# Will this change to a Trainium2 kernel pass its check?

The kernel runs 3 model parts in a row (bertl, olmo1, exaone) on the 8 cores of one Trainium2 chip. It is written with Tile and Bass and kept as a source tree under src/, which a build step joins into one file. The check builds it, runs it in the instruction-level simulator with the race detector on, and compares the outputs with a reference. The source before the change passes.

## The change

~~~diff
--- a/src/bertl/plan.py
+++ b/src/bertl/plan.py
@@ -14,7 +14,7 @@
     rows += [("b_wo", 147 * KB, (P, 1024), BF, "start", "b_out")]
     for i, n in enumerate(SPREAD):
         rows += [(f"b_{n}A", (183 + i) * KB, (P, 512), BF, "b_attend", "b_close"), (f"b_{n}B", 15 * KB + 512 * i, (P, 256), BF, "b_attend", "o_out")]
-    rows += [("b_vecA", 3 * KB, (2, 6, 512), BF, "start", "b_close"), ("b_vecB", 9 * KB, (4, 6, 256), BF, "start", "o_out")]
+    rows += [("b_vecA", 3 * KB, (2, 6, 512), BF, "start", "b_close"), ("b_vecB", 12 * KB, (4, 6, 256), BF, "start", "o_out")]
     rows += [("b_xo", 189 * KB, (96, 1024), BF, "start", "b_out")]
     rows += [(f"b_b{n}", 192 * KB + 32 * i, (P, 4 if n == "up" else 1), F32, "start", "b_down") for i, n in enumerate(("q", "k", "up"))]
     rows += [("b_bv", 192 * KB + 256, (P, P), BF, "start", "b_attend")]
@@ -33,6 +33,6 @@
         width = 512 if n == "A" else 256
         rows += [(f"b_x1t{n}", at, (P, width), BF, "b_out", "b_up"), (f"b_xg{n}", to * KB, (P, 8, width), BF, "b_out", "b_down")]
     for i, n in enumerate((*pieces("A"), *pieces("B"))):
-        rows += [(f"b_{x}{n}", (at + 2 * i) * KB, (P, 1024), BF, "b_attend", "o_out" if n in pieces("B") else "b_close") for x, at in (("s", 69), ("g", 81))]
+        rows += [(f"b_{x}{n}", (at + 2 * i) * KB, (P, 1024), BF, "b_attend", last) for x, at, last in (("s", 69, "o_enter"), ("g", 81, "o_out" if n in pieces("B") else "b_close"))]
     return rows
 
--- a/src/common/softmax.py
+++ b/src/common/softmax.py
@@ -40,9 +40,10 @@
         nc.vector.wait_ge(self.exped.sem, 2 * u + 2)
         with nc.allow_low_precision(reason="operand of a matmul with the identity"):
             self.recip.up(nc.vector.reciprocal(self.inv[:, u, :], self.sm[:, u % 2, 2:4]))
-    def turn(self, u):
+    def turn(self, u, wait=True):
         nc, m = self.k.nc, self.width(u)
-        nc.tensor.wait_ge(self.exped.sem, 2 * u + 2)
+        if wait:
+            nc.tensor.wait_ge(self.exped.sem, 2 * u + 2)
         if u >= 2:
             nc.tensor.wait_ge(*self.copied_at(u - 2))
         bank = self.tbank[u % len(self.tbank)][:].bitcast(BF)
--- a/src/exaone/keys.py
+++ b/src/exaone/keys.py
@@ -1,6 +1,6 @@
 from src.common.base import BF, P
 from src.common.order import end
-def run(k, lo, hi):
+def run(k, lo, hi, by_act=False):
     nc, t = k.nc, k.t
     flipped, by_ve, by_ac, freed = k.pe[0], k.ve[0], k.ac[0], {}
     banks = [k.bank[i] for i in (3, 0, 1, 2)]
@@ -14,7 +14,7 @@
                 ins = nc.tensor.transpose(bank[:, i * P : (i + 1) * P], src, t["ident"][:])
             made = flipped.up(ins)
             out = t[f"e_kT{u // 2}"][:, 2 * (u % 2) : 2 * (u % 2) + 2, :].rearrange("p b s -> p (b s)")
-            engine, copy, by = (nc.scalar, nc.scalar.copy, by_ac) if u % 2 else (nc.vector, nc.vector.tensor_copy, by_ve)
+            engine, copy, by = (nc.scalar, nc.scalar.copy, by_ac) if by_act or u % 2 else (nc.vector, nc.vector.tensor_copy, by_ve)
             engine.wait_ge(flipped.sem, made)
             freed[u] = by.sem, by.up(copy(out, bank))
             end(ends, by, t[f"e_kT{u // 2}"], banks[u % 4])
--- a/src/olmo1/attend.py
+++ b/src/olmo1/attend.py
@@ -12,7 +12,8 @@
         ins = nc.tensor.matmul(to[:, lo:m], t["ident"][:], t["causal"][:], start=False, stop=True)
     soft.scored.up(ins)
 def mix(k, soft, u, i, po, count):
-    k.nc.tensor.wait_ge(*soft.copied_at(u))
+    if soft:
+        k.nc.tensor.wait_ge(*soft.copied_at(u))
     for h in range(2):
         for j in range(i + 1):
             ins = k.nc.tensor.matmul(po[:, h, i % 2 * P : i % 2 * P + P], k.t["o_v"][:, j, h * P : (h + 1) * P], k.t["o_pT"][:, i % 2, h, j * P : (j + 1) * P], start=j == 0, stop=j == i, skip_group_check=True)
@@ -43,7 +44,6 @@
         nc.tensor.wait_ge(turned.sem, 6)
         score(k, soft, 0, 0)
         score(k, soft, 1, 1)
-        made.up(qkv.project(k, 1, 1, bank[5]))
         soft.turn(0)
         mix(k, soft, 0, 0, po, mixed)
         nc.tensor.wait_ge(*soft.copied_at(0))
@@ -55,9 +55,6 @@
                 ins = soft.spread(ro[:, h, u * P : (u + 1) * P], u, h)
         mixed.up(ins)
         mix(k, soft, 1, 1, po, mixed)
-        for v in range(2):
-            ins = qkv.values(k, 1, v, bank[7])
-        made.up(ins)
         for h in range(2):
             nc.vector.wait_ge(raw.sem, 3 + 2 * h)
             if h:
@@ -82,7 +79,7 @@
         soft.expo(1)
         nc.scalar.wait_ge(mixed.sem, 2)
         kept.up(nc.scalar.copy(t["o_r"][:], ro))
-        end(ends, made, t["o_ng"], *(t[f"o_raw{n}"] for n in "qkv"), t["swap"], bank[3], bank[5], bank[7])
+        end(ends, made, t["o_ng"], *(t[f"o_raw{n}"] for n in "qkv"), t["swap"], bank[3])
         end(ends, mixed, t["o_qk0"], t["o_qk1"], t["o_v"], t["o_p"], t["o_pT"], t["o_inv"], t["ident"], t["causal"])
         end(ends, soft.exped, *bank[0:2], t["o_sm"])
         end(ends, soft.copied, bank[4])
@@ -90,6 +87,14 @@
         end(ends, kept, bank[2])
         end(ends, turned, t["o_rope"], t["o_cst"])
         end(ends, scaled, t["o_mixT0"], t["o_r"], bank[6])
+def rest(k):
+    t, made = k.t, k.pe[3]
+    with k.section("o_rest") as ends:
+        made.up(qkv.project(k, 1, 1, k.bank[5]))
+        for v in range(2):
+            ins = qkv.values(k, 1, v, k.bank[7])
+        made.up(ins)
+        end(ends, made, t["o_ng"], *(t[f"o_raw{n}"] for n in "qkv"), k.bank[5], k.bank[7])
 def second(k):
     nc, t, bank = k.nc, k.t, k.bank
     made, raw, turned = k.pe[3], k.ac[3], k.ve[4]
@@ -107,38 +112,49 @@
         end(ends, made, t["swap"])
         end(ends, raw, t["o_v"], bank[7])
         end(ends, turned, t["o_rope"], t["o_cst"], t["o_qk0"], t["o_qk1"], bank[3], bank[5])
-def unit(k, i):
-    nc, t, bank = k.nc, k.t, k.bank
-    a, b, to = ((0, 1, 4), (3, 5, 7))[i - 2]
-    scores = [bank[j][:, 0 : (i + 1) * P].unsqueeze(1) for j in (a, b)]
-    last = i == 3
-    soft = Softmax(k, lambda u: (i + 1) * P, lambda u: scores, [bank[to]], t["o_p"], t["o_sm"], t["o_inv"][:, i - 2 : i - 1, :])
-    mixed, kept, scaled = k.pe[2], k.ac[1], k.ve[3]
-    po, ro = (bank[j][:].rearrange("p (h c) -> p h c", h=2) for j in (6, 2))
-    with k.section(f"o_unit{i}") as ends:
-        score(k, soft, 0, i)
-        soft.best(0)
-        soft.expo(0)
-        soft.inverse(0)
-        soft.turn(0)
-        copy(k, soft, 0, i)
-        if last:
-            nc.tensor.wait_ge(soft.recip.sem, 1)
-            for h in range(2):
-                for u in range(2):
-                    ins = k.nc.tensor.matmul(ro[:, h, u * P : (u + 1) * P], t["o_inv"][:, u, h : h + 1].to_broadcast([P, P]), t["ident"][:], start=True, stop=True, skip_group_check=True)
-            mixed.up(ins)
-            nc.scalar.wait_ge(mixed.sem, 1)
-            kept.up(nc.scalar.copy(t["o_r"][:], ro))
-            end(ends, kept, bank[2])
-        mix(k, soft, 0, i, po, mixed)
-        end(ends, mixed, t["o_qk0"], t["o_qk1"], t["o_v"], t["o_p"], t["o_pT"], t["ident"], t["causal"], *([t["o_inv"]] if last else [bank[6]]))
-        end(ends, soft.exped, bank[a], bank[b], t["o_sm"])
-        end(ends, soft.copied, bank[to])
-        end(ends, soft.recip, t["o_sm"], t["o_inv"])
-        if last:
-            nc.vector.wait_ge(kept.sem, 1)
-            nc.vector.wait_ge(mixed.sem, 2)
-            scale(k, 1, po, scaled)
-            end(ends, scaled, t["o_mixT1"], t["o_r"], bank[6])
+class Late:
+    def __init__(self, k, i):
+        self.k, self.i = k, i
+        self.a, self.b, self.to = ((0, 1, 4), (3, 5, 7))[i - 2]
+        scores = [k.bank[j][:, 0 : (i + 1) * P].unsqueeze(1) for j in (self.a, self.b)]
+        self.soft = Softmax(k, lambda u: (i + 1) * P, lambda u: scores, [k.bank[self.to]], k.t["o_p"], k.t["o_sm"], k.t["o_inv"][:, i - 2 : i - 1, :])
+        self.po, self.ro = (k.bank[j][:].rearrange("p (h c) -> p h c", h=2) for j in (6, 2))
+    def score(self):
+        k, t, soft = self.k, self.k.t, self.soft
+        with k.section(f"o_score{self.i}") as ends:
+            score(k, soft, 0, self.i)
+            soft.best(0)
+            soft.expo(0)
+            soft.inverse(0)
+            end(ends, soft.scored, t["o_qk0"], t["o_qk1"], t["ident"], t["causal"])
+            end(ends, soft.exped, k.bank[self.a], k.bank[self.b], t["o_p"], t["o_sm"])
+            end(ends, soft.recip, t["o_sm"], t["o_inv"])
+    def turn(self):
+        k, t, soft = self.k, self.k.t, self.soft
+        with k.section(f"o_turn{self.i}") as ends:
+            soft.turn(0, wait=False)
+            copy(k, soft, 0, self.i)
+            end(ends, soft.flipped, t["o_p"], t["ident"])
+            end(ends, soft.copied, t["o_pT"], k.bank[self.to])
+    def mix(self):
+        k, t, nc = self.k, self.k.t, self.k.nc
+        mixed, kept, scaled = k.pe[2], k.ac[1], k.ve[3]
+        last = self.i == 3
+        with k.section(f"o_mix{self.i}") as ends:
+            if last:
+                for h in range(2):
+                    for u in range(2):
+                        ins = nc.tensor.matmul(self.ro[:, h, u * P : (u + 1) * P], t["o_inv"][:, u, h : h + 1].to_broadcast([P, P]), t["ident"][:], start=True, stop=True, skip_group_check=True)
+                mixed.up(ins)
+                nc.scalar.wait_ge(mixed.sem, 1)
+                kept.up(nc.scalar.copy(t["o_r"][:], self.ro))
+                end(ends, kept, k.bank[2])
+                end(ends, mixed, t["o_inv"], t["ident"])
+            mix(k, None, 0, self.i, self.po, mixed)
+            end(ends, mixed, t["o_v"], t["o_pT"], k.bank[6])
+            if last:
+                nc.vector.wait_ge(kept.sem, 1)
+                nc.vector.wait_ge(mixed.sem, 2)
+                scale(k, 1, self.po, scaled)
+                end(ends, scaled, t["o_mixT1"], t["o_r"], k.bank[6])
 
--- a/src/olmo1/ffn.py
+++ b/src/olmo1/ffn.py
@@ -21,18 +21,18 @@
             acted.up(nc.scalar.activation(t["o_sgA"][:, j, :], k.bank[j % 4][:, 0:256], ACT.Silu))
         end(ends, made, *(t[f"o_wg{i}"] for i in range(8)), t["o_hgA"])
         end(ends, acted, t["o_sgA"], *(k.bank[j % 4] for j in range(lo, min(hi, lo + 4))))
-def ups(k, name):
+def ups(k, lo, hi):
     nc, t = k.nc, k.t
     made, done = k.pe[0], k.ve[0]
-    with k.section(f"o_ups{name}") as ends:
-        for j in range(8):
-            if j >= 4:
-                nc.tensor.wait_ge(done.sem, j - 3)
-            made.up(project(k, name, "u", j, k.bank[j % 4]))
-            nc.vector.wait_ge(made.sem, j + 1)
+    with k.section(f"o_ups{lo}") as ends:
+        for j in range(lo, hi):
+            if j >= lo + 4:
+                nc.tensor.wait_ge(done.sem, j - lo - 3)
+            made.up(project(k, "A", "u", j, k.bank[j % 4]))
+            nc.vector.wait_ge(made.sem, j - lo + 1)
             done.up(nc.vector.tensor_tensor(by_piece(t["o_hid"][:, j, :], 2), by_core(k.bank[j % 4][:, 0:256], 2), by_core(t["o_sgA"][:, j, :], 2), ALU.mult))
-        end(ends, made, t[f"o_hg{name}"], *(t[f"o_wu{i}"] for i in range(8)))
-        end(ends, done, t["o_sgA"], t["o_hid"], *k.bank[0:4])
+        end(ends, made, t["o_hgA"], *(t[f"o_wu{i}"] for i in range(8)))
+        end(ends, done, t["o_sgA"], t["o_hid"], *(k.bank[j % 4] for j in range(lo, min(hi, lo + 4))))
 def gate_up(k, name, lo, hi):
     nc, t = k.nc, k.t
     made = {"g": k.pe[0], "u": k.pe[1]}
--- a/src/olmo1/plan.py
+++ b/src/olmo1/plan.py
@@ -1,14 +1,14 @@
 from src.common.arena import KB
 from src.common.base import BF, F32, P
 def table():
-    rows = [(f"o_raw{n}", (131 + 8 * i) * KB, (P, 16, 256), BF, "b_up" if i else "b_out", "o_qkv") for i, n in enumerate("qkv")]
+    rows = [(f"o_raw{n}", at * KB, (P, 16, 256), BF, first, "o_qkv") for n, at, first in (("q", 155, "start"), ("k", 139, "b_up"), ("v", 147, "b_up"))]
     rows += [("o_fold", 163 * KB, (P, 4, 256), F32, "b_out", "b_down")]
-    rows += [(f"o_cs{i}", (12 + i) * KB, (P, 4, P), BF, "start", "o_enter") for i in range(2)]
-    rows += [("vec_a", 14 * KB, (P, 4, 4), BF, "start", "b_flip"), ("cols", 205 * KB + 512, (P, 16), F32, "b_flip", "b_down")]
+    rows += [(f"o_cs{i}", (9 + i) * KB, (P, 4, P), BF, "start", "o_enter") for i in range(2)]
+    rows += [("vec_a", 11 * KB, (P, 4, 4), BF, "start", "b_flip"), ("cols", 205 * KB + 512, (P, 16), F32, "b_flip", "b_down")]
     rows += [("o_cst", 194 * KB, (P, 2, 512), BF, "o_enter", "o_qkv")]
     rows += [("o_n0", 96 * KB, (P, 512), BF, "b_close", "o_enter"), ("o_nt", 97 * KB, (P, 512), BF, "b_close", "o_enter")]
     rows += [("o_ng", 175 * KB, (P, 8, 512), BF, "o_enter", "o_qkv")]
-    rows += [("o_rope", 3 * KB, (P, 4, 2, 256), BF, "o_qkv", "o_attend")]
+    rows += [("o_rope", 77 * KB, (P, 4, 2, 256), BF, "o_qkv", "o_attend")]
     rows += [(f"o_qk{h}", (188 + 2 * h) * KB, (P, 2, 512), BF, "o_qkv", "o_attend") for h in range(2)]
     rows += [("o_v", 192 * KB, (P, 4, 256), BF, "o_qkv", "o_attend")]
     rows += [("o_p", 184 * KB, (P, 2, 2, 512), BF, "o_attend", "o_attend"), ("o_pT", 163 * KB, (P, 2, 2, 512), BF, "o_attend", "o_attend")]
@@ -16,12 +16,12 @@
     rows += [("o_r", 201 * KB, (P, 2, 256), BF, "o_attend", "o_attend")]
     rows += [("o_sm", 205 * KB + 704, (P, 2, 4), F32, "o_attend", "o_attend"), ("o_inv", 205 * KB + 736, (P, 2, 2), BF, "o_attend", "o_attend")]
     rows += [("o_st0", 205 * KB + 768, (P, 12), F32, "b_close", "o_enter")]
-    rows += [("o_wo", 155 * KB, (P, 2, 2048), BF, "b_out", "o_out")]
-    for n, x, at in (("A", "s", (135, 139)), ("A", "g", (81, 85)), ("B", "s", (131, 151)), ("B", "g", (69, 73))):
+    rows += [("o_wo", 131 * KB, (P, 2, 2048), BF, "b_out", "o_out")]
+    for n, x, at in (("A", "s", (123, 127)), ("A", "g", (81, 85)), ("B", "s", (147, 151)), ("B", "g", (69, 73))):
         rows += [(f"o_{x}{n}{h}", at[h] * KB, (P, 2048), BF, "o_attend", "o_out") for h in range(2)]
     rows += [(f"o_wg{i}", (35 + 4 * i) * KB, (P, 2, 1024), BF, "o_qkv", "o_upB") for i in range(8)]
     rows += [(f"o_wu{i}", (67 + 4 * i) * KB, (P, 2, 1024), BF, "o_ffnA", "o_upB") for i in range(8)]
-    rows += [(f"o_wd{j}", (99 + 4 * j) * KB, (P, 2048), BF, "b_out", "o_downB") for j in range(8)]
+    rows += [(f"o_wd{j}", (99 + 4 * j) * KB, (P, 2048), BF, "o_out" if j < 6 else "o_ffnA", "o_downB") for j in range(8)]
     rows += [("o_gm", 183 * KB, (P, 512), BF, "o_attend", "o_out"), ("o_vec", 200 * KB, (4, 512), BF, "o_qkv", "o_out"), ("o_hid", 131 * KB, (P, 8, 256), BF, "o_ffnA", "o_downB")]
     rows += [("o_u", 196 * KB, (P, 512), F32, "o_out", "e_keys")]
     rows += [("o_sgA", 163 * KB, (P, 8, 256), BF, "o_ffnA", "o_ffnA")]
--- a/src/schedule.py
+++ b/src/schedule.py
@@ -31,7 +31,7 @@
     e_qkv.tables(k)
     b_loads.hidden(k, gate=(k.pe[2], 3))
     b_loads.own(k)
-    e_loads.past(k, "k", 0, 2)
+    o_loads.projections(k, "q")
     bridge(k, 7, 14)
     b_flip.run(k)
     out, got = ({n: [t[f"b_{x}{p}"] for p in pieces(n)] for n in "AB"} for x in "sg")
@@ -44,8 +44,7 @@
         o_tables.columns(k)
         b_out.spread(k, ("g_a", "b_a"))
         b_out.residual(k)
-        o_loads.projections(k, "q", gate=(k.pe[0], 1))
-        bridge(k, 5, 4)
+        bridge(k, 5, 8)
         b_out.add(k, "A")
         b_out.norm(k, "A", A)
         b_out.add(k, "B")
@@ -58,7 +57,6 @@
     o_fold.run(k, "q")
     bridge(k, 3, 6)
     o_loads.projections(k, "kv", gate=(k.pe[1], 1))
-    o_loads.output(k)
     with meeting(k, [*got["A"], *got["B"], t["o_ng"]], sems=4) as m:
         b_ffn.up(k, "A")
         for i in (0, 2):
@@ -66,8 +64,7 @@
             scatter(m, i // 2, got["A"][i : i + 2], out["A"][i : i + 2])
         b_ffn.up(k, "B")
         o_fold.run(k, "k")
-        e_loads.past(k, "k", 2, 4, gate=(k.pe[3], 1))
-        o_loads.hidden(k, "g", (0, 1))
+        o_loads.output(k, gate=(k.pe[3], 1))
         b_close.run(k, "A")
         b_ffn.down(k, "B", 0, 1)
         o_enter.norm(k)
@@ -78,47 +75,60 @@
     o_fold.run(k, "v")
     o_tables.run(k)
     o_enter.residual(k)
-    bridge(k, 7, 16)
+    bridge(k, 7, 24)
 def olmo1(k):
     t = k.t
     o_loads.gain(k)
-    o_loads.hidden(k, "g", range(2, 8), gate=(k.pe[3], 1))
+    e_loads.past(k, "k", 0, 4, gate=(k.pe[3], 1))
+    o_loads.hidden(k, "g", range(6))
     out, got = ({n: [t[f"o_{x}{n}{h}"] for h in range(2)] for n in "AB"} for x in "sg")
+    late = {i: o_attend.Late(k, i) for i in (2, 3)}
     with meeting(k, [*got["A"], *got["B"], t["o_hgA"]], sems=3) as m:
         o_attend.first(k)
         o_out.project(k, "A")
         scatter(m, 0, got["A"], out["A"])
+        o_attend.rest(k)
+        e_keys.run(k, 0, 2)
         o_attend.second(k)
-        o_attend.unit(k, 2)
+        e_keys.run(k, 2, 4)
+        late[2].score()
         o_out.spread(k)
-        o_loads.down(k, 0, 2, gate=(k.pe[1], 1))
+        o_loads.hidden(k, "g", (6, 7), gate=(k.pe[1], 1))
+        o_loads.down(k, 0, 1)
         o_out.add(k, "A")
         o_out.norm(k, "A")
         o_out.flip(k, "A")
         gather(m, 2, t["o_hgA"][:], t["o_htA"][:])
-        o_attend.unit(k, 3)
+        late[2].turn()
+        b_close.run(k, "B")
+        e_keys.run(k, 4, 6)
+        late[2].mix()
+        e_keys.run(k, 6, 8)
+        late[3].score()
+        o_ffn.gates(k, 0, 1)
+        late[3].turn()
+        o_ffn.gates(k, 1, 2)
+        late[3].mix()
+        o_ffn.gates(k, 2, 3)
         o_out.project(k, "B")
         scatter(m, 1, got["B"], out["B"])
     y0 = {n: k.nc.dram_tensor(f"y0{n}", [8, 128, g.width], BF) for n, g in GROUPS}
-    b_close.run(k, "B")
-    e_keys.run(k, 0, 8)
+    o_ffn.gates(k, 3, 7)
     e_attend.clear(k)
-    o_ffn.gates(k, 0, 3)
     o_out.add(k, "B")
     o_loads.hidden(k, "u", range(8))
-    o_loads.down(k, 2, 8)
+    o_loads.down(k, 1, 8)
     e_loads.queries(k)
     e_loads.past(k, "v", 0, 4)
     with meeting(k, [t["o_hgB"], *y0.values()]) as m:
-        o_ffn.gates(k, 3, 4)
+        o_ffn.gates(k, 7, 8)
         o_out.norm(k, "B")
-        o_ffn.gates(k, 4, 6)
+        o_ffn.ups(k, 0, 2)
         o_out.flip(k, "B")
-        o_ffn.gates(k, 6, 8)
         gather(m, 0, t["o_hgB"][:], t["o_htB"][:])
         for i, n in enumerate("AB"):
             gather(m, 1 + i, y0[n][:, :, :], t[f"b_y0{n}"][:])
-    o_ffn.ups(k, "A")
+        o_ffn.ups(k, 2, 8)
     store_y0(k, y0)
 def shares_of(k, name):
     return ([[k.t[f"o_d{x}{name}{h}{i}"] for h in range(2)] for i in range(3)] for x in "sg")
~~~

## Review

No result has been printed yet; the change moves tiles in two plan files and splits the attention of olmo1 into sections. What does src/schedule.py order before the change?

~~~text
$ cat -n src/schedule.py | sed -n '1,80p'
1	from src.bertl import attend as b_attend, close as b_close, ffn as b_ffn, flip as b_flip, loads as b_loads, out as b_out
2	from src.bertl import plan as b_plan
3	from src.bertl.config import A, B, GROUPS, pieces
4	from src.common import consts
5	from src.common.base import BF
6	from src.common.exchange import gather, gather_rows, meeting, scatter
7	from src.common.first import Stores
8	from src.common.warm import bridge
9	from src.exaone import attend as e_attend, ffn as e_ffn, keys as e_keys, loads as e_loads, out as e_out
10	from src.exaone import plan as e_plan, qkv as e_qkv
11	from src.olmo1 import attend as o_attend, close as o_close, enter as o_enter, ffn as o_ffn, fold as o_fold, loads as o_loads, out as o_out
12	from src.olmo1 import plan as o_plan, qkv as o_qkv, tables as o_tables
13	from src.olmo1.config import PARTS
14	LIFE = ["start", "b_flip", "b_qkv", "b_attend", "b_out", "b_up", "b_down", "b_close", "o_enter", "o_qkv", "o_attend", "o_out", "e_keys"]
15	LIFE += ["o_ffnA", "o_closeA", "e_qkv", "e_attend", "e_flip", "e_mix", "e_out", "e_norm", "e_ffn", "e_close", "o_upB", "o_downB", "o_closeB", "end"]
16	def place(k, arena):
17	    for table in (consts.table("start", "end"), b_plan.table(), o_plan.table(), e_plan.table()):
18	        arena.place(table, LIFE)
19	def run(k):
20	    bertl(k)
21	    olmo1(k)
22	    group_b(k)
23	def bertl(k):
24	    t = k.t
25	    b_loads.first(k)
26	    k.stores = Stores(k)
27	    consts.make(k.nc, t)
28	    b_loads.vectors(k)
29	    o_loads.first(k)
30	    e_loads.first(k)
31	    e_qkv.tables(k)
32	    b_loads.hidden(k, gate=(k.pe[2], 3))
33	    b_loads.own(k)
34	    e_loads.past(k, "k", 0, 2)
35	    bridge(k, 7, 14)
36	    b_flip.run(k)
37	    out, got = ({n: [t[f"b_{x}{p}"] for p in pieces(n)] for n in "AB"} for x in "sg")
38	    with meeting(k, [*got["A"], *got["B"], t["b_xgA"], t["b_xgB"]], sems=4) as m:
39	        b_attend.run(k)
40	        b_out.project(k, "A")
41	        scatter(m, 0, got["A"], out["A"])
42	        b_out.project(k, "B")
43	        scatter(m, 1, got["B"], out["B"])
44	        o_tables.columns(k)
45	        b_out.spread(k, ("g_a", "b_a"))
46	        b_out.residual(k)
47	        o_loads.projections(k, "q", gate=(k.pe[0], 1))
48	        bridge(k, 5, 4)
49	        b_out.add(k, "A")
50	        b_out.norm(k, "A", A)
51	        b_out.add(k, "B")
52	        b_out.flip(k, "A", A)
53	        gather(m, 2, t["b_xgA"][:], t["b_x1tA"][:])
54	        b_out.norm(k, "B", B)
55	        b_out.flip(k, "B", B)
56	        gather(m, 3, t["b_xgB"][:], t["b_x1tB"][:])
57	    b_out.spread(k, ("g_m", "b_m"))
58	    o_fold.run(k, "q")
59	    bridge(k, 3, 6)
60	    o_loads.projections(k, "kv", gate=(k.pe[1], 1))
61	    o_loads.output(k)
62	    with meeting(k, [*got["A"], *got["B"], t["o_ng"]], sems=4) as m:
63	        b_ffn.up(k, "A")
64	        for i in (0, 2):
65	            b_ffn.down(k, "A", i, i + 2)
66	            scatter(m, i // 2, got["A"][i : i + 2], out["A"][i : i + 2])
67	        b_ffn.up(k, "B")
68	        o_fold.run(k, "k")
69	        e_loads.past(k, "k", 2, 4, gate=(k.pe[3], 1))
70	        o_loads.hidden(k, "g", (0, 1))
71	        b_close.run(k, "A")
72	        b_ffn.down(k, "B", 0, 1)
73	        o_enter.norm(k)
74	        b_ffn.down(k, "B", 1, 2)
75	        o_enter.flip(k)
76	        gather(m, 3, t["o_ng"][:], t["o_nt"][:])
77	        scatter(m, 2, got["B"], out["B"])
78	    o_fold.run(k, "v")
79	    o_tables.run(k)
80	    o_enter.residual(k)
~~~

The order of bertl is known from line 23 on; the life stages are at lines 14 and 15. The placement rule in src/common/arena.py decides whether overlapping rows are refused. In the change e_keys and o_ffn.gates(k, 0, 1) to o_ffn.gates(k, 2, 3) now run inside the first olmo1 meeting. Which rule places rows, and does a stage overlap get refused or only shared?

~~~text
$ cat -n src/common/arena.py | sed -n '1,23p'
1	from src.common.base import BF, F32, P
2	KB = 1024
3	SIZE = 207 * KB
4	class Arena:
5	    def __init__(self, k, stack):
6	        self.k, nc = k, k.nc
7	        stack.enter_context(nc.sbuf_tensor("arena", [P, SIZE // 4], F32))
8	        self.base, self.placed = nc.sbuf_base - SIZE, []
9	        k.bank = [nc.alloc_psum_tensor(f"bank{i}", [P, 512], F32) for i in range(8)]
10	    def place(self, table, life):
11	        for name, at, shape, dtype, first, last in table:
12	            size = (2 if dtype == BF else 4) * _product(shape[1:])
13	            a, b = life.index(first), life.index(last)
14	            assert at % 32 == 0 and at + size <= SIZE and a <= b, name
15	            for other, lo, hi, c, d in self.placed:
16	                assert at >= hi or at + size <= lo or a > d or b < c, f"{name} meets {other}"
17	            self.placed.append((name, at, at + size, a, b))
18	            self.k.t[name] = self.k.nc.alloc_sbuf_tensor_at(name, list(shape), dtype, offset=self.base + at)
19	def _product(shape):
20	    n = 1
21	    for s in shape:
22	        n *= s
23	    return n
~~~

Lines 15 to 16 of src/common/arena.py refuse two rows whose bytes meet while their inclusive stages meet; a use of a tile outside the stages its row states is not seen there. Which rows does src/olmo1/plan.py hold?

~~~text
$ cat -n src/olmo1/plan.py | sed -n '1,43p'
1	from src.common.arena import KB
2	from src.common.base import BF, F32, P
3	def table():
4	    rows = [(f"o_raw{n}", (131 + 8 * i) * KB, (P, 16, 256), BF, "b_up" if i else "b_out", "o_qkv") for i, n in enumerate("qkv")]
5	    rows += [("o_fold", 163 * KB, (P, 4, 256), F32, "b_out", "b_down")]
6	    rows += [(f"o_cs{i}", (12 + i) * KB, (P, 4, P), BF, "start", "o_enter") for i in range(2)]
7	    rows += [("vec_a", 14 * KB, (P, 4, 4), BF, "start", "b_flip"), ("cols", 205 * KB + 512, (P, 16), F32, "b_flip", "b_down")]
8	    rows += [("o_cst", 194 * KB, (P, 2, 512), BF, "o_enter", "o_qkv")]
9	    rows += [("o_n0", 96 * KB, (P, 512), BF, "b_close", "o_enter"), ("o_nt", 97 * KB, (P, 512), BF, "b_close", "o_enter")]
10	    rows += [("o_ng", 175 * KB, (P, 8, 512), BF, "o_enter", "o_qkv")]
11	    rows += [("o_rope", 3 * KB, (P, 4, 2, 256), BF, "o_qkv", "o_attend")]
12	    rows += [(f"o_qk{h}", (188 + 2 * h) * KB, (P, 2, 512), BF, "o_qkv", "o_attend") for h in range(2)]
13	    rows += [("o_v", 192 * KB, (P, 4, 256), BF, "o_qkv", "o_attend")]
14	    rows += [("o_p", 184 * KB, (P, 2, 2, 512), BF, "o_attend", "o_attend"), ("o_pT", 163 * KB, (P, 2, 2, 512), BF, "o_attend", "o_attend")]
15	    rows += [(f"o_mixT{i}", (198 + i) * KB, (P, 2, 256), BF, "o_attend", "o_out") for i in range(2)]
16	    rows += [("o_r", 201 * KB, (P, 2, 256), BF, "o_attend", "o_attend")]
17	    rows += [("o_sm", 205 * KB + 704, (P, 2, 4), F32, "o_attend", "o_attend"), ("o_inv", 205 * KB + 736, (P, 2, 2), BF, "o_attend", "o_attend")]
18	    rows += [("o_st0", 205 * KB + 768, (P, 12), F32, "b_close", "o_enter")]
19	    rows += [("o_wo", 155 * KB, (P, 2, 2048), BF, "b_out", "o_out")]
20	    for n, x, at in (("A", "s", (135, 139)), ("A", "g", (81, 85)), ("B", "s", (131, 151)), ("B", "g", (69, 73))):
21	        rows += [(f"o_{x}{n}{h}", at[h] * KB, (P, 2048), BF, "o_attend", "o_out") for h in range(2)]
22	    rows += [(f"o_wg{i}", (35 + 4 * i) * KB, (P, 2, 1024), BF, "o_qkv", "o_upB") for i in range(8)]
23	    rows += [(f"o_wu{i}", (67 + 4 * i) * KB, (P, 2, 1024), BF, "o_ffnA", "o_upB") for i in range(8)]
24	    rows += [(f"o_wd{j}", (99 + 4 * j) * KB, (P, 2048), BF, "b_out", "o_downB") for j in range(8)]
25	    rows += [("o_gm", 183 * KB, (P, 512), BF, "o_attend", "o_out"), ("o_vec", 200 * KB, (4, 512), BF, "o_qkv", "o_out"), ("o_hid", 131 * KB, (P, 8, 256), BF, "o_ffnA", "o_downB")]
26	    rows += [("o_u", 196 * KB, (P, 512), F32, "o_out", "e_keys")]
27	    rows += [("o_sgA", 163 * KB, (P, 8, 256), BF, "o_ffnA", "o_ffnA")]
28	    rows += [("o_sg", 163 * KB, (P, 2, 256), BF, "o_closeA", "o_upB")]
29	    for i, n in enumerate("AB"):
30	        rows += [
31	            (f"o_yd{n}", (202 + i) * KB, (P, 512), BF, "o_enter", "o_out"),
32	            (f"o_x1{n}", (175 + 2 * i) * KB, (P, 512), F32, "o_out", "o_close" + n),
33	            (f"o_h2{n}", (179 + i) * KB, (P, 512), BF, "o_out", "o_ffnA"),
34	            (f"o_ht{n}", (181 + i) * KB, (P, 512), BF, "o_out", "o_ffnA"),
35	            (f"o_hg{n}", (184 if i else 167) * KB, (P, 8, 512), BF, "e_keys" if i else "o_out", "o_upB" if i else "o_ffnA"),
36	            (f"o_st{n}", 205 * KB + 832 + 64 * i, (P, 12), F32, "o_out", "o_out"),
37	        ]
38	    rows += [("o_y1A", 164 * KB, (P, 512), BF, "o_closeA", "end"), ("o_allA", 51 * KB, (P, 8, 512), BF, "o_downB", "end")]
39	    for i in range(3):
40	        rows += [(f"o_allB{i}", (59 + 8 * i) * KB, (P, 8, 512), BF, "o_downB", "end"), (f"o_y1B{i}", (83 + i) * KB, (P, 512), BF, "o_downB", "end")]
41	        for n, first, last in (("A", "o_ffnA", "o_closeA"), ("B", "o_downB", "o_closeB")):
42	            rows += [(f"o_d{x}{n}{h}{i}", (base + 4 * h + (0, 2, 3)[i]) * KB, (P, 512 if i else 1024), BF, first, last) for x, base in (("s", 135), ("g", 143)) for h in range(2)]
43	    return rows
~~~

Which rows does src/bertl/plan.py hold, at which offsets and until which stage?

~~~text
$ cat -n src/bertl/plan.py | sed -n '1,37p'
1	from src.bertl.config import GROUPS, SPREAD, pieces
2	from src.common.arena import KB
3	from src.common.base import BF, F32, P
4	def table():
5	    rows = [(f"b_x{i}", (99 + 2 * i) * KB, (P, 1024), BF, "start", "b_flip") for i in range(6)]
6	    rows += [(f"b_xt{b}", (111 + 6 * b) * KB, (P, 8, 384), BF, "b_flip", "b_attend") for b in range(2)]
7	    rows += [(f"b_w{n}", (123 + 2 * i) * KB, (P, 8, P), BF, "start", "b_attend") for i, n in enumerate("qkv")]
8	    for b in range(2):
9	        rows += [(f"b_{n}t{b}", 129 * KB + 768 * (2 * i + b), (P, 384), BF, "b_qkv", "b_attend") for i, n in enumerate("qk")]
10	        rows += [(f"b_v{b}", 132 * KB + 768 * b, (P, 3, P), BF, "b_qkv", "b_attend")]
11	        rows += [(f"b_r{b}", 145 * KB + 512 + 768 * b, (P, 384), BF, "b_attend", "b_attend")]
12	        rows += [(f"b_pT{b}", 136 * KB + 512 + 4608 * b, (P, 2, 3, 384), BF, "b_attend", "b_attend")]
13	    rows += [("b_p", 133 * KB + 512, (P, 2, 2, 384), BF, "b_attend", "b_attend"), ("b_sm", 192 * KB + 512, (P, 2, 4), F32, "b_attend", "b_attend"), ("b_inv", 192 * KB + 544, (P, 6, 2), BF, "b_attend", "b_attend")]
14	    rows += [("b_wo", 147 * KB, (P, 1024), BF, "start", "b_out")]
15	    for i, n in enumerate(SPREAD):
16	        rows += [(f"b_{n}A", (183 + i) * KB, (P, 512), BF, "b_attend", "b_close"), (f"b_{n}B", 15 * KB + 512 * i, (P, 256), BF, "b_attend", "o_out")]
17	    rows += [("b_vecA", 3 * KB, (2, 6, 512), BF, "start", "b_close"), ("b_vecB", 9 * KB, (4, 6, 256), BF, "start", "o_out")]
18	    rows += [("b_xo", 189 * KB, (96, 1024), BF, "start", "b_out")]
19	    rows += [(f"b_b{n}", 192 * KB + 32 * i, (P, 4 if n == "up" else 1), F32, "start", "b_down") for i, n in enumerate(("q", "k", "up"))]
20	    rows += [("b_bv", 192 * KB + 256, (P, P), BF, "start", "b_attend")]
21	    rows += [("b_mixT", 199 * KB + 512, (P, 6, P), BF, "b_attend", "b_out")]
22	    rows += [("b_wup", 35 * KB, (P, 8, 512), BF, "start", "b_down"), ("b_wdn", 43 * KB, (P, 4, 1024), BF, "start", "o_enter")]
23	    for n, g in GROUPS:
24	        a = n == "A"
25	        rows += [
26	            (f"b_z{n}", (195 if a else 17) * KB, (P, g.width), F32, "b_out", "b_close" if a else "o_out"),
27	            (f"b_hid{n}", (63 if a else 67) * KB, (P, 4, 8 * g.tok), BF, "b_up", "b_down" if a else "o_enter"),
28	            (f"b_x1{n}", 93 * KB + (0 if a else 1024), (P, g.width), BF, "b_out", "o_out"),
29	            (f"b_st{n}", 98 * KB + (0 if a else 64), (P, 12), F32, "b_out", "o_out"),
30	            (f"b_y0{n}", 204 * KB + (0 if a else 1024), (P, g.width), BF, "b_close", "o_out"),
31	        ]
32	    for n, at, to in (("A", 94 * KB + 512, 51), ("B", 95 * KB + 512, 59)):
33	        width = 512 if n == "A" else 256
34	        rows += [(f"b_x1t{n}", at, (P, width), BF, "b_out", "b_up"), (f"b_xg{n}", to * KB, (P, 8, width), BF, "b_out", "b_down")]
35	    for i, n in enumerate((*pieces("A"), *pieces("B"))):
36	        rows += [(f"b_{x}{n}", (at + 2 * i) * KB, (P, 1024), BF, "b_attend", "o_out" if n in pieces("B") else "b_close") for x, at in (("s", 69), ("g", 81))]
37	    return rows
~~~

Which rows does src/exaone/plan.py hold, at which offsets and until which stage?

~~~text
$ cat -n src/exaone/plan.py | sed -n '1,24p'
1	from src.common.arena import KB
2	from src.common.base import BF, F32, P
3	def table():
4	    rows = [("e_g", 2048, (P, 64), BF, "start", "b_flip"), ("e_cs", 2176, (P, 2, 32), BF, "start", "b_flip"), ("e_tab", 206 * KB + 512, (P, 2, 64), F32, "start", "e_qkv")]
5	    rows += [(f"e_kp{i}", (19 + 4 * i) * KB, (P, 4, 8, 64), BF, "b_up", "e_keys") for i in range(4)]
6	    rows += [(f"e_kT{i}", (3 + 4 * i) * KB, (P, 4, 512), BF, "e_keys", "e_attend") for i in range(4)]
7	    rows += [(f"e_vp{i}", (19 + 4 * i) * KB, (P, 4, 8, 64), BF, "o_ffnA", "e_mix") for i in range(4)]
8	    rows += [(f"e_w{n}", at * KB, (P, 16, m), BF, "o_ffnA", "e_qkv") for n, at, m in (("q", 151, 256), ("k", 159, 64), ("v", 161, 64))]
9	    rows += [(f"e_wo{i}", (192 + 4 * i) * KB, (P, 2048), BF, "o_ffnA", "e_out") for i in range(2)]
10	    rows += [("e_wg", 135 * KB, (P, 16, 512), BF, "e_qkv", "e_ffn"), *((f"e_wu{i}", (151 + 4 * i if i < 3 else 19) * KB, (P, 4, 512), BF, "e_attend" if i < 3 else "e_out", "e_ffn") for i in range(4))]
11	    rows += [(f"e_wd{i}", (3 + 4 * i) * KB, (P, 2048), BF, "e_flip", "e_close") for i in range(4)]
12	    rows += [("e_xr", 167 * KB, (P, 4, 512), BF, "o_closeA", "e_qkv"), ("e_parts0", 171 * KB, (P, 4, 512), BF, "o_closeA", "e_norm"), ("e_parts1", 167 * KB, (P, 4, 512), BF, "e_ffn", "e_close")]
13	    rows += [("e_x1", 175 * KB, (P, 512), F32, "e_qkv", "e_close"), ("e_y", 179 * KB, (P, 512), F32, "e_out", "e_close"), ("e_part", 181 * KB, (P, 512), BF, "e_out", "e_close")]
14	    rows += [(f"e_g{n}", (182 + i) * KB, (P, 512), BF, "o_closeA", "e_close") for i, n in enumerate("am")]
15	    rows += [("e_qb", 200 * KB, (P, 16, 32), BF, "o_ffnA", "e_attend"), ("e_xT", 201 * KB, (P, 17, 16), BF, "o_ffnA", "e_qkv")]
16	    rows += [("e_mT", 201 * KB + 544, (P, 2, 32), BF, "o_ffnA", "e_out"), ("e_hid", 201 * KB + 672, (P, 4, 32), BF, "o_ffnA", "e_close")]
17	    rows += [("e_kn", 201 * KB + 928, (P, 16), BF, "e_attend", "e_attend"), ("e_rs", 201 * KB + 960, (P, 2), F32, "e_qkv", "e_qkv")]
18	    rows += [("e_u", 202 * KB, (P, 2, 64), F32, "e_qkv", "e_qkv"), ("e_v", 202 * KB + 512, (P, 2, 64), F32, "e_qkv", "e_qkv"), ("e_qd", 203 * KB, (P, 2, 2, 64), BF, "e_qkv", "e_attend")]
19	    rows += [("e_vn", 203 * KB + 512, (16, 64), BF, "e_qkv", "e_mix"), ("e_sm", 203 * KB + 640, (P, 8), F32, "e_attend", "e_mix"), ("e_pnm", 203 * KB + 672, (P, 16), BF, "e_attend", "e_flip")]
20	    rows += [("e_pn", 203 * KB + 704, (16, P), BF, "e_flip", "e_mix"), *((f"e_p{i}", (204 - 39 * i) * KB, (P, 4, P), BF, "e_attend", "e_flip") for i in range(2))]
21	    rows += [("e_pT", 179 * KB, (P, 2, 4, P), BF, "e_flip", "e_mix"), ("e_m", 181 * KB, (P, 256), BF, "e_mix", "e_mix")]
22	    rows += [("e_xb", 165 * KB, (P, 512), BF, "e_out", "e_close"), ("e_x1h", 166 * KB, (P, 256), BF, "e_norm", "e_ffn")]
23	    rows += [("e_sg", 166 * KB + 512, (P, 4, 16), BF, "e_ffn", "e_ffn"), ("e_ss", 166 * KB + 640, (P, 2), F32, "e_out", "e_close")]
24	    return rows
~~~

The plan gives e_kT0 to e_kT3 at 3, 7, 11 and 15 KB from stage e_keys on, and o_rope now lies at 77 KB where b_s pieces lie. Stages of the plan do not order anything at run time by themselves. How does src/common/order.py order sections that name tiles?

~~~text
$ cat -n src/common/order.py | sed -n '1,31p'
1	from contextlib import contextmanager
2	class Count:
3	    def __init__(self, tc, name):
4	        self.sem, self.n, self.past = tc.alloc_semaphore(name), 0, 0
5	    def up(self, ins, by=1):
6	        ins.then_inc(self.sem, by)
7	        self.n += by
8	        return self.n
9	class Kit:
10	    def __init__(self, tc, ins, outs):
11	        self.tc, self.nc, self.ins, self.outs = tc, tc.nc, ins, outs
12	        for name, n in (("pe", 4), ("ac", 4), ("ve", 5), ("po", 3)):
13	            setattr(self, name, [Count(tc, f"{name}{i}") for i in range(n)])
14	        self.counts = [*self.pe, *self.ac, *self.ve, *self.po]
15	        self.t = {}
16	    @contextmanager
17	    def section(self, name):
18	        for c in self.counts:
19	            c.past, c.n = c.past + c.n, 0
20	        ends, done = [], {}
21	        with self.tc.tile_critical(name=name, done=done):
22	            yield ends
23	            for c in self.counts:
24	                if c.n:
25	                    done[c.sem, c.n] = []
26	            for c, n, tensors in ends:
27	                done.setdefault((c.sem, n), []).extend(x[:] for x in tensors)
28	def end(ends, count, *tensors, at=None):
29	    ends.append((count, count.n if at is None else at, tensors))
30	def after(engine, count):
31	    engine.wait_ge(count.sem, count.n)
~~~

The sections o_score, o_turn and o_mix split one section; their tile ends matter. What does src/olmo1/attend.py hold before the change?

~~~text
$ cat -n src/olmo1/attend.py | sed -n '1,80p'
1	from src.common.base import ACT, ALU, P
2	from src.common.order import after, end
3	from src.common.shares import by_core, by_piece
4	from src.common.softmax import Softmax
5	from src.olmo1 import qkv
6	def score(k, soft, u, i):
7	    nc, t = k.nc, k.t
8	    lo, m = i * P, (i + 1) * P
9	    for h in range(2):
10	        to, qk = soft.head(u, h), t[f"o_qk{h}"]
11	        nc.tensor.matmul(to, qk[:, 0, lo:m], qk[:, 1, 0:m], start=True, stop=False)
12	        ins = nc.tensor.matmul(to[:, lo:m], t["ident"][:], t["causal"][:], start=False, stop=True)
13	    soft.scored.up(ins)
14	def mix(k, soft, u, i, po, count):
15	    k.nc.tensor.wait_ge(*soft.copied_at(u))
16	    for h in range(2):
17	        for j in range(i + 1):
18	            ins = k.nc.tensor.matmul(po[:, h, i % 2 * P : i % 2 * P + P], k.t["o_v"][:, j, h * P : (h + 1) * P], k.t["o_pT"][:, i % 2, h, j * P : (j + 1) * P], start=j == 0, stop=j == i, skip_group_check=True)
19	    count.up(ins)
20	def copy(k, soft, u, i):
21	    soft.copy(u, k.t["o_pT"][:, i % 2, :, 0 : (i + 1) * P].rearrange("p h (j c) -> p h j c", c=P))
22	def scale(k, g, po, count):
23	    for h in range(2):
24	        count.up(k.nc.vector.tensor_tensor(by_piece(k.t[f"o_mixT{g}"][:, h, :], 2), by_core(po[:, h, :], 2), by_core(k.t["o_r"][:, h, :], 2), ALU.mult))
25	def first(k):
26	    nc, t, bank = k.nc, k.t, k.bank
27	    scores = [bank[u][:, 0 : 256 * (u + 1)].rearrange("p (h m) -> p h m", h=2) for u in range(2)]
28	    soft = Softmax(k, lambda u: (u + 1) * P, lambda u: scores[u : u + 1], [bank[4], bank[4]], t["o_p"], t["o_sm"], t["o_inv"])
29	    made, mixed = k.pe[3], k.pe[2]
30	    raw, kept = k.ac[3], k.ac[1]
31	    turned, scaled = k.ve[4], k.ve[3]
32	    po, ro = (bank[i][:].rearrange("p (h c) -> p h c", h=2) for i in (6, 2))
33	    with k.section("o_first") as ends:
34	        for h in range(2):
35	            made.up(qkv.project(k, 0, h, bank[h]))
36	        nc.tensor.wait_ge(raw.sem, 3)
37	        made.up(qkv.swap(k, bank[0], 0))
38	        qkv.values(k, 0, 0, bank[2])
39	        nc.tensor.wait_ge(raw.sem, 5)
40	        made.up(qkv.swap(k, bank[1], 1))
41	        made.up(qkv.values(k, 0, 1, bank[2]))
42	        made.up(qkv.project(k, 1, 0, bank[3]))
43	        nc.tensor.wait_ge(turned.sem, 6)
44	        score(k, soft, 0, 0)
45	        score(k, soft, 1, 1)
46	        made.up(qkv.project(k, 1, 1, bank[5]))
47	        soft.turn(0)
48	        mix(k, soft, 0, 0, po, mixed)
49	        nc.tensor.wait_ge(*soft.copied_at(0))
50	        soft.turn(1)
51	        nc.tensor.wait_ge(soft.recip.sem, 2)
52	        nc.tensor.wait_ge(raw.sem, 6)
53	        for h in range(2):
54	            for u in range(2):
55	                ins = soft.spread(ro[:, h, u * P : (u + 1) * P], u, h)
56	        mixed.up(ins)
57	        mix(k, soft, 1, 1, po, mixed)
58	        for v in range(2):
59	            ins = qkv.values(k, 1, v, bank[7])
60	        made.up(ins)
61	        for h in range(2):
62	            nc.vector.wait_ge(raw.sem, 3 + 2 * h)
63	            if h:
64	                after(nc.vector, turned)
65	            qkv.turn(k, 0, h, bank[h], h, turned, (made.sem, 3 + h))
66	        soft.best(0)
67	        soft.best(1)
68	        for u in range(2):
69	            soft.inverse(u)
70	            copy(k, soft, u, u)
71	        nc.vector.wait_ge(kept.sem, 1)
72	        nc.vector.wait_ge(mixed.sem, 3)
73	        scale(k, 0, po, scaled)
74	        raw.up(nc.scalar.activation(t["junk"][:], t["half"][:], ACT.Exp))
75	        end(ends, raw, t["junk"], t["half"])
76	        for h in range(2):
77	            nc.scalar.wait_ge(made.sem, 1 + h)
78	            qkv.keep(k, bank[h], h, raw)
79	        nc.scalar.wait_ge(made.sem, 5)
80	        raw.up(nc.scalar.copy(t["o_v"][:, 0:2, :], bank[2][:].rearrange("p (t c) -> p t c", t=2)))
~~~

Line 42 writes project(k, 1, 0) into bank 3 in o_first. The changed schedule puts e_keys.run(k, 0, 2) before o_attend.second. Which PSUM bank does each unit of src/exaone/keys.py use?

~~~text
$ cat -n src/exaone/keys.py | sed -n '1,22p'
1	from src.common.base import BF, P
2	from src.common.order import end
3	def run(k, lo, hi):
4	    nc, t = k.nc, k.t
5	    flipped, by_ve, by_ac, freed = k.pe[0], k.ve[0], k.ac[0], {}
6	    banks = [k.bank[i] for i in (3, 0, 1, 2)]
7	    with k.section(f"e_keys{lo}") as ends:
8	        for u in range(lo, hi):
9	            bank = banks[u % 4][:].bitcast(BF)
10	            if u >= lo + 4:
11	                nc.tensor.wait_ge(*freed[u - 4])
12	            for i in range(8):
13	                src = t[f"e_kp{u // 2}"][:, 2 * (u % 2) + i // 4, 2 * (i % 4) : 2 * (i % 4) + 2, :].rearrange("p c e -> p (c e)")
14	                ins = nc.tensor.transpose(bank[:, i * P : (i + 1) * P], src, t["ident"][:])
15	            made = flipped.up(ins)
16	            out = t[f"e_kT{u // 2}"][:, 2 * (u % 2) : 2 * (u % 2) + 2, :].rearrange("p b s -> p (b s)")
17	            engine, copy, by = (nc.scalar, nc.scalar.copy, by_ac) if u % 2 else (nc.vector, nc.vector.tensor_copy, by_ve)
18	            engine.wait_ge(flipped.sem, made)
19	            freed[u] = by.sem, by.up(copy(out, bank))
20	            end(ends, by, t[f"e_kT{u // 2}"], banks[u % 4])
21	            end(ends, flipped, t[f"e_kp{u // 2}"])
22	        end(ends, flipped, t["ident"])
~~~

Apart from line 75, the end calls of o_first for the tiles it writes are still to see. What does o_second read from banks 3, 5 and 7, and what does it wait for?

~~~text
$ cat -n src/olmo1/attend.py | sed -n '80,143p'
80	        raw.up(nc.scalar.copy(t["o_v"][:, 0:2, :], bank[2][:].rearrange("p (t c) -> p t c", t=2)))
81	        soft.expo(0)
82	        soft.expo(1)
83	        nc.scalar.wait_ge(mixed.sem, 2)
84	        kept.up(nc.scalar.copy(t["o_r"][:], ro))
85	        end(ends, made, t["o_ng"], *(t[f"o_raw{n}"] for n in "qkv"), t["swap"], bank[3], bank[5], bank[7])
86	        end(ends, mixed, t["o_qk0"], t["o_qk1"], t["o_v"], t["o_p"], t["o_pT"], t["o_inv"], t["ident"], t["causal"])
87	        end(ends, soft.exped, *bank[0:2], t["o_sm"])
88	        end(ends, soft.copied, bank[4])
89	        end(ends, soft.recip, t["o_sm"])
90	        end(ends, kept, bank[2])
91	        end(ends, turned, t["o_rope"], t["o_cst"])
92	        end(ends, scaled, t["o_mixT0"], t["o_r"], bank[6])
93	def second(k):
94	    nc, t, bank = k.nc, k.t, k.bank
95	    made, raw, turned = k.pe[3], k.ac[3], k.ve[4]
96	    with k.section("o_second") as ends:
97	        for h in range(2):
98	            qkv.keep(k, bank[3 + 2 * h], h, raw)
99	            after(nc.tensor, raw)
100	            made.up(qkv.swap(k, bank[3 + 2 * h], h))
101	        raw.up(nc.scalar.copy(t["o_v"][:, 2:4, :], bank[7][:].rearrange("p (t c) -> p t c", t=2)))
102	        for h in range(2):
103	            nc.vector.wait_ge(raw.sem, 2 + 2 * h)
104	            if h:
105	                after(nc.vector, turned)
106	            qkv.turn(k, 1, h, bank[3 + 2 * h], h, turned, (made.sem, 1 + h))
107	        end(ends, made, t["swap"])
108	        end(ends, raw, t["o_v"], bank[7])
109	        end(ends, turned, t["o_rope"], t["o_cst"], t["o_qk0"], t["o_qk1"], bank[3], bank[5])
110	def unit(k, i):
111	    nc, t, bank = k.nc, k.t, k.bank
112	    a, b, to = ((0, 1, 4), (3, 5, 7))[i - 2]
113	    scores = [bank[j][:, 0 : (i + 1) * P].unsqueeze(1) for j in (a, b)]
114	    last = i == 3
115	    soft = Softmax(k, lambda u: (i + 1) * P, lambda u: scores, [bank[to]], t["o_p"], t["o_sm"], t["o_inv"][:, i - 2 : i - 1, :])
116	    mixed, kept, scaled = k.pe[2], k.ac[1], k.ve[3]
117	    po, ro = (bank[j][:].rearrange("p (h c) -> p h c", h=2) for j in (6, 2))
118	    with k.section(f"o_unit{i}") as ends:
119	        score(k, soft, 0, i)
120	        soft.best(0)
121	        soft.expo(0)
122	        soft.inverse(0)
123	        soft.turn(0)
124	        copy(k, soft, 0, i)
125	        if last:
126	            nc.tensor.wait_ge(soft.recip.sem, 1)
127	            for h in range(2):
128	                for u in range(2):
129	                    ins = k.nc.tensor.matmul(ro[:, h, u * P : (u + 1) * P], t["o_inv"][:, u, h : h + 1].to_broadcast([P, P]), t["ident"][:], start=True, stop=True, skip_group_check=True)
130	            mixed.up(ins)
131	            nc.scalar.wait_ge(mixed.sem, 1)
132	            kept.up(nc.scalar.copy(t["o_r"][:], ro))
133	            end(ends, kept, bank[2])
134	        mix(k, soft, 0, i, po, mixed)
135	        end(ends, mixed, t["o_qk0"], t["o_qk1"], t["o_v"], t["o_p"], t["o_pT"], t["ident"], t["causal"], *([t["o_inv"]] if last else [bank[6]]))
136	        end(ends, soft.exped, bank[a], bank[b], t["o_sm"])
137	        end(ends, soft.copied, bank[to])
138	        end(ends, soft.recip, t["o_sm"], t["o_inv"])
139	        if last:
140	            nc.vector.wait_ge(kept.sem, 1)
141	            nc.vector.wait_ge(mixed.sem, 2)
142	            scale(k, 1, po, scaled)
143	            end(ends, scaled, t["o_mixT1"], t["o_r"], bank[6])
~~~

The halves of project are written in o_first and read in o_second through src/olmo1/qkv.py. Which bank bytes do project, values, keep and swap touch?

~~~text
$ cat -n src/olmo1/qkv.py | sed -n '1,30p'
1	from src.common.base import ACT, ALU, P
2	from src.olmo1.config import SCALE
3	TILES = [(4 * q + b, b * 128 + q * 64) for b in range(4) for q in range(2)]
4	def project(k, g, h, bank):
5	    for i, n in enumerate("qk"):
6	        for j, (kt, at) in enumerate(TILES):
7	            w, x = k.t[f"o_raw{n}"][:, kt, 128 * h : 128 * h + 128], k.t["o_ng"][:, :, at + 32 * g : at + 32 * g + 32]
8	            ins = k.nc.tensor.matmul(bank[:, 256 * i : 256 * i + 256], w, x, start=not i and not j, stop=j == 7, skip_group_check=True)
9	    return ins
10	def values(k, g, v, bank):
11	    for j, (kt, at) in enumerate(TILES):
12	        for r in range(4):
13	            x = k.t["o_ng"][:, 4 * v + r, at + 32 * g : at + 32 * g + 32]
14	            to = bank[32 * r : 32 * r + 32, v * 256 : v * 256 + 256]
15	            ins = k.nc.tensor.matmul(to, x, k.t["o_rawv"][:, kt, :], start=not v and not j, stop=j == 7, skip_group_check=True)
16	    return ins
17	def keep(k, bank, ring, count):
18	    for i, scale in enumerate((SCALE, 1.0)):
19	        count.up(k.nc.scalar.activation(k.t["o_rope"][:, ring, i, :], bank[:, 256 * i : 256 * i + 256], ACT.Copy, scale=scale))
20	def swap(k, bank, ring):
21	    return k.nc.tensor.matmul(bank[:], k.t["swap"][:], k.t["o_rope"][:, ring, :, :].rearrange("p n c -> p (n c)"), start=True, stop=True)
22	def turn(k, g, h, bank, ring, count, swapped):
23	    nc, t = k.nc, k.t
24	    cos, sin = (t["o_cst"][:, i, 256 * g : 256 * g + 256].unsqueeze(1).to_broadcast([P, 2, 256]) for i in (0, 1))
25	    a, b = t["o_rope"][:, 2, :, :], t["o_rope"][:, 3, :, :]
26	    count.up(nc.vector.tensor_tensor(a, t["o_rope"][:, ring, :, :], cos, ALU.mult))
27	    nc.vector.wait_ge(*swapped)
28	    count.up(nc.vector.tensor_tensor(b, bank[:].rearrange("p (n c) -> p n c", n=2), sin, ALU.mult))
29	    nc.vector.wait_ge(count.sem, count.n)
30	    return count.up(nc.vector.tensor_tensor(t[f"o_qk{h}"][:, :, 256 * g : 256 * g + 256], a, b, ALU.add))
~~~

src/exaone/keys.py lines 6 and 9 give unit 0 bank 3, and lines 12 to 14 rewrite all of it, while line 98 of src/olmo1/attend.py reads bank 3 in o_second: hazard one. Others may lie in the split softmax waits and placements. Where do counters sit in src/common/softmax.py?

~~~text
$ cat -n src/common/softmax.py | sed -n '1,64p'
1	from src.common.base import ACT, ALU, BF, P, X
2	class Softmax:
3	    def __init__(self, k, width, scores, tbank, p, sm, inv, by_act=()):
4	        self.k, self.width, self.scores, self.tbank, self.p, self.sm, self.inv = k, width, scores, tbank, p, sm, inv
5	        self.max_at = {}
6	        self.scored, self.flipped = k.pe[0:2]
7	        self.maxed, self.recip, self.copied = k.ve[0:3]
8	        self.exped, self.copied_act = k.ac[0], k.ac[2]
9	        self.by_act = by_act
10	    def copied_at(self, u):
11	        n = sum(v in self.by_act for v in range(u + 1))
12	        return (self.copied_act.sem, n) if u in self.by_act else (self.copied.sem, u + 1 - n)
13	    def head(self, u, h):
14	        xs = self.scores(u)
15	        return xs[h % len(xs)][:, h // len(xs), :]
16	    def room(self, u):
17	        if u >= 2:
18	            self.k.nc.tensor.wait_ge(self.exped.sem, 2 * u - 2)
19	    def best(self, u):
20	        nc, h = self.k.nc, 0
21	        nc.vector.wait_ge(self.scored.sem, u + 1)
22	        if u >= 2:
23	            nc.vector.wait_ge(self.exped.sem, 2 * u - 2)
24	        for x in self.scores(u):
25	            n = x.shape[1]
26	            at = self.maxed.up(nc.vector.tensor_reduce(self.sm[:, u % 2, h : h + n], x, X, ALU.max, negate=True))
27	            self.max_at |= {(u, h + i): at for i in range(n)}
28	            h += n
29	    def expo(self, u):
30	        nc, m = self.k.nc, self.width(u)
31	        if u >= 2:
32	            nc.scalar.wait_ge(self.flipped.sem, u - 1)
33	            nc.scalar.wait_ge(self.recip.sem, u - 1)
34	        for h in range(2):
35	            nc.scalar.wait_ge(self.maxed.sem, self.max_at[u, h])
36	            sums = self.sm[:, u % 2, 2 + h : 3 + h]
37	            self.exped.up(nc.scalar.activation(self.p[:, u % 2, h, 0:m], self.head(u, h), ACT.Exp, bias=self.sm[:, u % 2, h : h + 1], scale=1.0, accum_out=sums))
38	    def inverse(self, u):
39	        nc = self.k.nc
40	        nc.vector.wait_ge(self.exped.sem, 2 * u + 2)
41	        with nc.allow_low_precision(reason="operand of a matmul with the identity"):
42	            self.recip.up(nc.vector.reciprocal(self.inv[:, u, :], self.sm[:, u % 2, 2:4]))
43	    def turn(self, u):
44	        nc, m = self.k.nc, self.width(u)
45	        nc.tensor.wait_ge(self.exped.sem, 2 * u + 2)
46	        if u >= 2:
47	            nc.tensor.wait_ge(*self.copied_at(u - 2))
48	        bank = self.tbank[u % len(self.tbank)][:].bitcast(BF)
49	        for h in range(2):
50	            for j in range(0, m, P):
51	                ins = nc.tensor.transpose(bank[:, h * m + j : h * m + j + P], self.p[:, u % 2, h, j : j + P], self.k.t["ident"][:])
52	        self.flipped.up(ins)
53	    def copy(self, u, out):
54	        nc, m = self.k.nc, self.width(u)
55	        src = self.tbank[u % len(self.tbank)][:].bitcast(BF)[:, 0 : 2 * m].rearrange("p (h j c) -> p h j c", h=2, c=P)
56	        if u in self.by_act:
57	            nc.scalar.wait_ge(self.flipped.sem, u + 1)
58	            self.copied_act.up(nc.scalar.copy(out, src))
59	        else:
60	            nc.vector.wait_ge(self.flipped.sem, u + 1)
61	            self.copied.up(nc.vector.tensor_copy(out, src))
62	    def spread(self, out, u, h):
63	        lhs = self.inv[:, u, h : h + 1].to_broadcast([P, out.shape[0]])
64	        return self.k.nc.tensor.matmul(out, lhs, self.k.t["ident"][:], start=True, stop=True, skip_group_check=True)
~~~

src/common/softmax.py has fixed counters. Does the check end as wrong values after e_keys.run(k, 0, 2) overwrites bank 3 before o_second reads it?

## Verdict

1. The change places e_keys.run(k, 0, 2) between o_attend.first and o_attend.second. Formerly e_keys ran after unit 3.
2. attend.py line 42 writes the q and k projections of group 1, head 0 into bank 3. Line 98 reads them in o_second. keys.py line 6 starts its bank list with 3, so unit 0 transposes past keys over all 2 KB of bank 3 (lines 12 to 14). Nothing restores it; project(k, 1, 0) stays in first.
3. The end calls on bank 3 (made, then by_ve) order the three accesses, so this is likely neither a race nor an unwritten read. Pairs of bf16 keys read as F32 are likely finite. o_qk0 columns 256 to 511 become wrong, and units 2 and 3 use them.
4. Softmax: turn drops its wait on exped, but o_score ends o_p at exped; mix drops copied, but o_turn ends o_pT at copied.
5. Placement: o_rope at 77 to 81 KB starts at o_qkv, after b_s ends at o_enter; b_vecB takes 12 to 15 KB, o_cs 9 to 11 KB, vec_a 11 KB. o_wd6 and o_wd7 start at o_ffnA, after o_sA at 123 to 131 KB. No meeting was found.
6. How Tile orders sections was not read, and stays open with low weight.

Forecast: wrong values.

## The check

~~~text
tile_stack_bertl_olmo1_exaone.py: 41 modules, 1759 lines
Relative error of output 0 in the simulator: 3.572e-03
Relative error of output 1 in the simulator: 1.938e-01
Relative error of output 2 in the simulator: 9.200e-03
E   AssertionError: relative error 1.937807e-01 > 2e-2 in output 1
E   assert 0.19378073832870768 < 0.02
1 failed
~~~

## Finding the cause

The check compared output 1 with relative error 1.938e-01 against 2e-2, while outputs 0 and 2 were printed at 3.572e-03 and 9.200e-03, so it ended as wrong values. Does output 1 pass once units 0 and 1 of e_keys stay off bank 3?

The message names output 1, the result of olmo1. In src/olmo1/attend.py, first runs project(k, 1, 0, bank[3]), and the values stay in bank 3 until qkv.keep reads them in second. The change in src/schedule.py puts e_keys.run(k, 0, 2) between the two. In src/exaone/keys.py line 6 starts the bank list with 3, so unit 0 writes transposed past keys over the projection. The reads are ordered and stay within tensor bank3, so nothing raised; q and k of head 0, group 1 are wrong. With the order 0, 1, 2, 3, units 0 and 1 use banks 0 and 1, and bank 3 is first taken by unit 3 in e_keys.run(k, 2, 4), after second.

~~~diff
--- a/src/exaone/keys.py
+++ b/src/exaone/keys.py
@@ -3,7 +3,7 @@
 def run(k, lo, hi, by_act=False):
     nc, t = k.nc, k.t
     flipped, by_ve, by_ac, freed = k.pe[0], k.ve[0], k.ac[0], {}
-    banks = [k.bank[i] for i in (3, 0, 1, 2)]
+    banks = [k.bank[i] for i in (0, 1, 2, 3)]
     with k.section(f"e_keys{lo}") as ends:
         for u in range(lo, hi):
             bank = banks[u % 4][:].bitcast(BF)
~~~

The check likely passes: output 1 drops below 2e-2, likely to around 1e-2 or less, and outputs 0 and 2 keep their errors of 3.572e-03 and 9.200e-03. No other hazard is expected to appear.

~~~text
tile_stack_bertl_olmo1_exaone.py: 41 modules, 1759 lines
Relative error of output 0 in the simulator: 3.572e-03
Relative error of output 1 in the simulator: 6.363e-03
Relative error of output 2 in the simulator: 9.200e-03
1 passed
~~~

## Why

In src/olmo1/attend.py, first writes the query and key projections of group 1, head 0 into bank 3, and second reads them through qkv.keep. The change to src/schedule.py placed e_keys.run(k, 0, 2) between the two, and the bank list in src/exaone/keys.py began with 3, so unit 0 put transposed past keys over the projections. The changed kernel gave output 1 a relative error of 1.938e-01 against the limit of 2e-2. With only that list reordered to 0, 1, 2, 3, the error was 6.363e-03 and the check passed; outputs 0 and 2 kept their errors. In these runs, output 1 failed where a key unit wrote bank 3 between the projection in first and its read in second, and held where key units wrote bank 3 only after second.

Read before the verdict: src/schedule.py:1-80, src/common/arena.py:1-23, src/olmo1/plan.py:1-43, src/bertl/plan.py:1-37, src/exaone/plan.py:1-24, src/common/order.py:1-31, src/olmo1/attend.py:1-80, src/exaone/keys.py:1-22, src/olmo1/attend.py:80-143, src/olmo1/qkv.py:1-30, src/common/softmax.py:1-64.
